# Will this change to a Trainium2 kernel pass its check?

The kernel runs 4 model parts in a row (deberta, vae, musicgen, opt350) on the 8 cores of one Trainium2 chip. It is written with Tile and Bass and kept as a source tree under src/, which a build step joins into one file. The check builds it, runs it in the instruction-level simulator with the race detector on, and compares the outputs with a reference. The source before the change passes.

## The change

~~~diff
--- a/src/deberta/attention.py
+++ b/src/deberta/attention.py
@@ -15,7 +15,7 @@
         self.wide, self.narrow = [env.banks("sa"), env.banks("sa")], env.banks("sb")
         self.early, self.late, self.acc = env.banks("t", BF), env.banks("t", BF), env.banks("o")
         self.c = {n: Counter(env.tc, f"att_{n}") for n in ("wide", "narrow", "half", "min", "exp", "early", "late", "copied", "lcopied", "product", "div", "inv", "store")}
-        self.tiles = [kt, v, *self.s, *self.p, *self.pt, *self.m, *self.low, self.inv, *self.wide, self.narrow, self.early, self.late, self.acc, *others]
+        self.tiles = [kt, v, *self.s, *self.p, *self.pt, *self.m, *self.low, self.inv, *self.wide, self.narrow, self.early, self.late, self.acc, env.consts.wide, *others]
     def scores_wide(self, u):
         c, pe, ps = self.c, self.env.nc.tensor, self.wide[u.i % 2]
         c["half"].wait(pe, u.i - 1)
@@ -87,6 +87,11 @@
         c["inv"].mark(dve.reciprocal(self.inv[:, :n], acc[:, :, E]))
         c["inv"].wait(dve, batch.number + 1)
         c["div"].mark(dve.tensor_tensor(out=self.m[batch.number % 2][:, :n, :], in0=acc[:, :, 0:E], in1=self.inv[:, :n].unsqueeze(2).to_broadcast([128, n, E]), op=ALU.mult))
+    def warm(self, n):
+        c, pe, wide = self.c, self.env.nc.tensor, self.env.consts.wide
+        c["min"].wait(pe, self.units)
+        for _ in range(n):
+            pe.matmul(self.wide[0][:, :512], lhsT=wide[:, :128], rhs=wide[:], start=True, stop=True)
     def store(self, batch):
         c, act = self.c, self.env.nc.scalar
         c["early"].wait(act, c["early"].n)
@@ -121,6 +126,8 @@
                     self.scores_narrow(ahead)
                 if behind:
                     self.copy_late(behind)
+                    if not now:
+                        self.warm(2)
                     self.product(behind)
                 if ended:
                     self.store(ended)
@@ -130,6 +137,8 @@
                 if behind and behind.slot == len(behind.batch.units) - 1:
                     ended = behind.batch
                     self.divide(ended, behind.i)
+                if not (now or behind):
+                    self.warm(4)
             early = [(self.c["store"], batches[main - 1].stored, [batches[0].send])]
             keys.update(done(self.c.values(), self.tiles + [batches[-1].send], early))
 class Batch:
--- a/src/deberta/layer.py
+++ b/src/deberta/layer.py
@@ -14,12 +14,14 @@
         inp, self.x, self.w = self.inputs, {}, {}
         inp.identify("act", "vector")
         self.bv, self.heads = inp.value_bias(), inp.head_vectors()
-        for name, i, n in (("", 2, 1), ("v", 3, 1), ("", 4, 2), ("k", 6, 2), ("q", 8, 2), ("", 0, 2)):
+        for name, i, n in (("", 2, 1), ("v", 3, 1), ("", 4, 2), ("k", 6, 2), ("q", 8, 2)):
             self.x |= inp.x_tiles(i, n)
             if name:
                 self.w[name] = inp.head_columns(name)
         inp.identify("sync")
-        self.tables = {n: inp.table(n) for n in "abr"}
+        self.tables = {"a": inp.table("a")}
+        self.x |= inp.x_tiles(0, 2)
+        self.tables |= {n: inp.table(n) for n in "br"}
     def load_rest(self):
         inp = self.inputs
         self.own_main, self.own_rest = inp.own_rows()
@@ -51,11 +53,12 @@
             else:
                 v.add(i - 1)
         k.add(768, 512)
+        inp.negate(self.tables["a"])
         for i in (0, 1):
             transpose_tile(env, xt, i, self.x[i])
             v.add(9 if i == 0 else 0)
+        self.q.rest()
         k.add(0, 256)
-        inp.negate(self.tables["a"])
         self.q.second()
         v.add(1)
         self.kt, self.v = k.t, v.v
@@ -63,7 +66,6 @@
             inp.negate(self.tables[n])
     def attend(self):
         env = self.env
-        self.q.rest()
         send, send_rest = env.arena("d_send"), env.arena("d_send_rest")
         self.mix_main, self.mix_rest = env.arena("d_mix"), env.arena("d_mix_rest")
         x = Exchange(env, [self.mix_main[:], self.mix_rest[:]], sems=2)
--- a/src/deberta/plan.py
+++ b/src/deberta/plan.py
@@ -10,7 +10,7 @@
     Buf("d_vec1", (128,), BF, "d_in", "d_in"),
     Buf("d_vec1T", (2,), F32, "d_in", "d_in"),
     Buf("d_bv", (128,), BF, "d_in", "d_in"),
-    Buf("d_qtmp", (512,), F32, "d_in", "d_att"),
+    Buf("d_qtmp", (512,), F32, "d_in", "d_in", 2),
     Buf("d_neg", (1,), F32, "d_in", "d_att"),
     Buf("d_pick", (2,), F32, "d_in", "d_att"),
     Buf("d_kT", (T,), BF, "d_in", "d_att"),
--- a/src/deberta/project.py
+++ b/src/deberta/project.py
@@ -25,7 +25,7 @@
     def __init__(self, env, w, bias, xt):
         nc = env.nc
         self.env, self.w, self.xt = env, w, xt
-        self.a, self.b, self.t = env.arena("d_qa"), env.arena("d_qb"), env.arena("d_qtmp")
+        self.a, self.b = env.arena("d_qa"), env.arena("d_qb")
         nc.gpsimd.memset(self.a[E:128, :], 0.0)
         nc.gpsimd.memset(self.b[0:E, :], 0.0)
         self.neg, self.pick = env.arena("d_neg"), env.arena("d_pick")
@@ -35,7 +35,7 @@
         out = self.a[0:E, lo : lo + n].rearrange("p (a b) -> p a b", b=128)
         self.env.nc.scalar.activation(out=out, in_=backwards(ps[0:E, :n]), func=ACT.Identity, bias=self.neg[0:E, :], scale=-SCALE)
     def _even(self, ps):
-        t = self.t[E:128, : ps.shape[1]].rearrange("p (a b) -> p a b", b=128)
+        t = self.env.arena("d_qtmp")[E:128, : ps.shape[1]].rearrange("p (a b) -> p a b", b=128)
         self.env.nc.vector.tensor_scalar(out=t, in0=backwards(ps), scalar1=self.pick[E:128, 0:1], scalar2=self.neg[E:128, :], op0=ALU.mult, op1=ALU.add)
         return t
     def _odd(self, ps, t, at):
~~~

## Review

The diff changes attention.py, layer.py, plan.py and project.py, all under src/deberta. What do the lines of attention.py show about the counters, the banks and the tiles list?

~~~text
$ cat -n src/deberta/attention.py | sed -n '1,80p'
1	from src.common.consts import EVEN, ODD
2	from src.common.counters import Counter, done
3	from src.common.env import ACT, ALU, BF
4	from src.deberta.config import E, MAIN0, RT, T
5	SPLIT = 4
6	class Unit:
7	    def __init__(self, head, q, bias):
8	        self.head, self.q, self.bias = head, q, bias
9	class Attention:
10	    def __init__(self, env, kt, v, others):
11	        self.env, self.kt, self.v = env, kt, v
12	        new = lambda n: [env.arena(n), env.arena(n)]
13	        self.s, self.p, self.pt, self.m = new("d_s"), new("d_p"), new("d_pT"), new("d_mixn")
14	        self.low, self.inv = new("d_low"), env.arena("d_inv")
15	        self.wide, self.narrow = [env.banks("sa"), env.banks("sa")], env.banks("sb")
16	        self.early, self.late, self.acc = env.banks("t", BF), env.banks("t", BF), env.banks("o")
17	        self.c = {n: Counter(env.tc, f"att_{n}") for n in ("wide", "narrow", "half", "min", "exp", "early", "late", "copied", "lcopied", "product", "div", "inv", "store")}
18	        self.tiles = [kt, v, *self.s, *self.p, *self.pt, *self.m, *self.low, self.inv, *self.wide, self.narrow, self.early, self.late, self.acc, *others]
19	    def scores_wide(self, u):
20	        c, pe, ps = self.c, self.env.nc.tensor, self.wide[u.i % 2]
21	        c["half"].wait(pe, u.i - 1)
22	        for at in (0, 512):
23	            last = pe.matmul(ps[:, at : at + 512], lhsT=u.q, rhs=self.kt[:, at : at + 512], start=True, stop=True)
24	        c["wide"].mark(last)
25	    def scores_narrow(self, u):
26	        c, pe = self.c, self.env.nc.tensor
27	        c["min"].wait(pe, u.i)
28	        c["narrow"].mark(pe.matmul(self.narrow[:, :256], lhsT=u.q, rhs=self.kt[:, 1024:1280], start=True, stop=True))
29	    def minimum(self, u):
30	        c, dve, s, low = self.c, self.env.nc.vector, self.s[u.i % 2], self.low[u.i % 2]
31	        args = dict(scale=1.0, op0=ALU.add, op1=ALU.min)
32	        c["exp"].wait(dve, u.i - 1)
33	        c["wide"].wait(dve, u.i + 1)
34	        first = dve.tensor_tensor_reduce(out=s[:, :1024], in0=self.wide[u.i % 2][:], in1=u.bias[:, :1024], scalar=3.0e38, accum_out=low[:, 0:1], **args)
35	        c["half"].mark(first)
36	        c["narrow"].wait(dve, u.i + 1)
37	        c["half"].wait(dve, u.i + 1)
38	        last = dve.tensor_tensor_reduce(out=s[:, 1024:], in0=self.narrow[:, :256], in1=u.bias[:, 1024:], scalar=low[:, 0:1], accum_out=low[:, 1:2], **args)
39	        c["min"].mark(last)
40	    def weights(self, u):
41	        c, act = self.c, self.env.nc.scalar
42	        c["late"].wait(act, u.i - 1)
43	        c["min"].wait(act, u.i + 1)
44	        c["exp"].mark(act.activation(out=self.p[u.i % 2][:], in_=self.s[u.i % 2][:], func=ACT.Exp, bias=self.low[u.i % 2][:, 1:2], scale=-1.0))
45	    def turn_early(self, u, ended):
46	        c, pe, ident, n = self.c, self.env.nc.tensor, self.env.consts.ident, u.i if u else self.units
47	        c["copied"].wait(pe, n)
48	        c["store"].wait(pe, c["store"].n)
49	        if u:
50	            c["exp"].wait(pe, u.i + 1)
51	            for r in range(SPLIT):
52	                last = pe.transpose(self.early[:, 128 * r : 128 * (r + 1)], self.p[u.i % 2][:, 128 * r : 128 * (r + 1)], ident[:])
53	        if ended:
54	            c["div"].wait(pe, ended.number + 1)
55	            for i, v in enumerate(ended.units):
56	                at = 128 * (SPLIT + i)
57	                last = pe.transpose(self.early[E * v.head : E * (v.head + 1), at : at + 128], self.m[ended.number % 2][:, i, :], ident[:])
58	        c["early"].mark(last)
59	    def turn_late(self, u):
60	        c, pe = self.c, self.env.nc.tensor
61	        c["lcopied"].wait(pe, u.i)
62	        for r in range(SPLIT, RT):
63	            last = pe.transpose(self.late[:, 128 * (r - SPLIT) : 128 * (r - SPLIT + 1)], self.p[u.i % 2][:, 128 * r : 128 * (r + 1)], self.env.consts.ident[:])
64	        c["late"].mark(last)
65	    def copy_early(self, u):
66	        c, dve = self.c, self.env.nc.vector
67	        c["early"].wait(dve, u.i + 1)
68	        c["product"].wait(dve, u.i - 1)
69	        c["copied"].mark(dve.tensor_copy(out=self.pt[u.i % 2][:, : 128 * SPLIT], in_=self.early[:, : 128 * SPLIT]))
70	    def copy_late(self, u):
71	        c, act = self.c, self.env.nc.scalar
72	        c["late"].wait(act, u.i + 1)
73	        c["product"].wait(act, u.i - 1)
74	        c["lcopied"].mark(act.copy(out=self.pt[u.i % 2][:, 128 * SPLIT :], in_=self.late[:, : 128 * (RT - SPLIT)]))
75	    def product(self, u):
76	        c, pe = self.c, self.env.nc.tensor
77	        c["div"].wait(pe, u.batch.number)
78	        c["copied"].wait(pe, u.i + 1)
79	        c["lcopied"].wait(pe, u.i + 1)
80	        for r in range(RT):
~~~

src/deberta/attention.py continues past line 80, with the unit loop into which warm is inserted. In what order does the loop call scores, copies, products, divide and store, and what does the critical section hand back at its end?

~~~text
$ cat -n src/deberta/attention.py | sed -n '81,158p'
81	            last = pe.matmul(self.acc[:, 65 * u.slot : 65 * u.slot + 65], lhsT=self.pt[u.i % 2][:, 128 * r : 128 * (r + 1)], rhs=self.v[:, r, u.head, :], start=r == 0, stop=r == RT - 1)
82	        c["product"].mark(last)
83	    def divide(self, batch, last_unit):
84	        c, dve, n = self.c, self.env.nc.vector, len(batch.units)
85	        c["product"].wait(dve, last_unit + 1)
86	        acc = self.acc[:, : 65 * n].rearrange("p (u c) -> p u c", c=65)
87	        c["inv"].mark(dve.reciprocal(self.inv[:, :n], acc[:, :, E]))
88	        c["inv"].wait(dve, batch.number + 1)
89	        c["div"].mark(dve.tensor_tensor(out=self.m[batch.number % 2][:, :n, :], in0=acc[:, :, 0:E], in1=self.inv[:, :n].unsqueeze(2).to_broadcast([128, n, E]), op=ALU.mult))
90	    def store(self, batch):
91	        c, act = self.c, self.env.nc.scalar
92	        c["early"].wait(act, c["early"].n)
93	        c["copied"].wait(act, c["copied"].n)
94	        for inst in batch.store(self.early[:, 128 * SPLIT :]):
95	            c["store"].mark(inst)
96	        batch.stored = c["store"].n
97	    def run(self, batches, main):
98	        flat, ended = [], None
99	        for number, b in enumerate(batches):
100	            b.number = number
101	            for slot, u in enumerate(b.units):
102	                u.i, u.slot, u.batch = len(flat), slot, b
103	                flat.append(u)
104	        self.units = len(flat)
105	        get = lambda i: flat[i] if 0 <= i < len(flat) else None
106	        keys = {}
107	        with self.env.tc.tile_critical(name="attention", done=keys):
108	            for i in range(-2, len(flat) + 2):
109	                ahead, following, now, behind = get(i + 2), get(i + 1), get(i), get(i - 1)
110	                if now:
111	                    self.weights(now)
112	                if following:
113	                    self.minimum(following)
114	                if ahead:
115	                    self.scores_wide(ahead)
116	                if now or ended:
117	                    self.turn_early(now, ended)
118	                if now:
119	                    self.copy_early(now)
120	                if ahead:
121	                    self.scores_narrow(ahead)
122	                if behind:
123	                    self.copy_late(behind)
124	                    self.product(behind)
125	                if ended:
126	                    self.store(ended)
127	                    ended = None
128	                if now:
129	                    self.turn_late(now)
130	                if behind and behind.slot == len(behind.batch.units) - 1:
131	                    ended = behind.batch
132	                    self.divide(ended, behind.i)
133	            early = [(self.c["store"], batches[main - 1].stored, [batches[0].send])]
134	            keys.update(done(self.c.values(), self.tiles + [batches[-1].send], early))
135	class Batch:
136	    def __init__(self, units, store, send):
137	        self.units, self.store, self.send = units, store, send
138	def forwards(x):
139	    return x.rearrange("p (a b) -> p a b", b=128)[:, :, ::-1]
140	def batches(env, q, tables, send, send_rest):
141	    ta, tb, tr = (tables[n] for n in "abr")
142	    act, col = env.nc.scalar, env.consts.col
143	    def store_a(first):
144	        return lambda ps: [act.copy(out=send[0:E, first : first + 4, :], in_=forwards(ps[0:E, :]))]
145	    def halves(out, src):
146	        return [act.activation(out=out(4 * h), in_=src, func=ACT.Copy, scale=col(mask, E, 128)) for h, mask in ((0, EVEN), (1, ODD))]
147	    def rest_rows(lo, hi, first, n):
148	        return send_rest[lo:hi, first : first + n, :].rearrange("p s t -> p (s t)").rearrange("p (a b) -> p a b", b=128)
149	    def store_b(ps):
150	        return halves(lambda first: send[E:128, first : first + 4, :], forwards(ps[E:128, :]))
151	    def store_rest(ps):
152	        a = act.copy(out=rest_rows(0, E, 0, 8), in_=forwards(ps[0:E, 0:256]))
153	        return [a, *halves(lambda first: rest_rows(E, 128, first, 4), forwards(ps[E:128, 256:384]))]
154	    a = [Unit(0, q.a[:, MAIN0 + 128 * k : MAIN0 + 128 * (k + 1)], ta[:, 896 - 128 * k : 896 - 128 * k + T]) for k in range(8)]
155	    b = [Unit(1, q.b[:, 128 * k : 128 * (k + 1)], tb[:, 384 - 128 * k : 384 - 128 * k + T]) for k in range(4)]
156	    rest = [Unit(0, q.a[:, 128 * k : 128 * (k + 1)], ta[:, 1152 - 128 * k : 1152 - 128 * k + T]) for k in range(2)]
157	    rest.append(Unit(1, q.b[:, 512:640], tr[:, 0:T]))
158	    return [Batch(a[0:4], store_a(0), send), Batch(b, store_b, send), Batch(a[4:8], store_a(4), send), Batch(rest, store_rest, send_rest)]
~~~

The diff moves q.rest, negate and x_tiles in src/deberta/layer.py. What is the full order of loads, projections and attention in that file?

~~~text
$ cat -n src/deberta/layer.py | sed -n '1,80p'
1	from src.common.env import ACT
2	from src.common.exchange import Collect, Exchange
3	from src.deberta.attention import Attention, batches
4	from src.deberta.config import KD, MAIN0, OWN_MAIN, OWN_REST, T
5	from src.deberta.inputs import Inputs
6	from src.deberta.mlp import Main
7	from src.deberta.project import Keys, Queries, Values, transpose_tile
8	from src.deberta.rest import Rest
9	class Layer:
10	    def __init__(self, env):
11	        self.env = env
12	        self.inputs = Inputs(env)
13	    def load_first(self):
14	        inp, self.x, self.w = self.inputs, {}, {}
15	        inp.identify("act", "vector")
16	        self.bv, self.heads = inp.value_bias(), inp.head_vectors()
17	        for name, i, n in (("", 2, 1), ("v", 3, 1), ("", 4, 2), ("k", 6, 2), ("q", 8, 2), ("", 0, 2)):
18	            self.x |= inp.x_tiles(i, n)
19	            if name:
20	                self.w[name] = inp.head_columns(name)
21	        inp.identify("sync")
22	        self.tables = {n: inp.table(n) for n in "abr"}
23	    def load_rest(self):
24	        inp = self.inputs
25	        self.own_main, self.own_rest = inp.own_rows()
26	        self.mlp_w = {"wo": inp.output_weight()}
27	        self.cols, self.vectors = inp.vectors()
28	        self.mlp_w["up"], self.mlp_w["down"] = inp.mlp_weights()
29	    def project(self):
30	        env, inp = self.env, self.inputs
31	        xt = env.arena("d_xT")
32	        for i in (2, 3):
33	            transpose_tile(env, xt, i, self.x[i])
34	        inp.arrange(self.w["v"])
35	        v = Values(env, self.w["v"], self.bv, xt)
36	        v.add(2)
37	        for i in (4, 5):
38	            transpose_tile(env, xt, i, self.x[i])
39	            v.add(i - 1)
40	        self.heads.turn()
41	        inp.arrange(self.w["k"])
42	        k = Keys(env, self.w["k"], self.heads["k"], xt)
43	        self.q = Queries(env, self.w["q"], self.heads["q"], xt)
44	        k.add(256, 512)
45	        v.add(5)
46	        for i in (6, 7, 8, 9):
47	            transpose_tile(env, xt, i, self.x[i])
48	            if i == 6:
49	                inp.arrange(self.w["q"])
50	                self.q.first()
51	            else:
52	                v.add(i - 1)
53	        k.add(768, 512)
54	        for i in (0, 1):
55	            transpose_tile(env, xt, i, self.x[i])
56	            v.add(9 if i == 0 else 0)
57	        k.add(0, 256)
58	        inp.negate(self.tables["a"])
59	        self.q.second()
60	        v.add(1)
61	        self.kt, self.v = k.t, v.v
62	        for n in "br":
63	            inp.negate(self.tables[n])
64	    def attend(self):
65	        env = self.env
66	        self.q.rest()
67	        send, send_rest = env.arena("d_send"), env.arena("d_send_rest")
68	        self.mix_main, self.mix_rest = env.arena("d_mix"), env.arena("d_mix_rest")
69	        x = Exchange(env, [self.mix_main[:], self.mix_rest[:]], sems=2)
70	        self.load_rest()
71	        att = Attention(env, self.kt, self.v, [self.q.a, self.q.b, *self.tables.values(), env.consts.ident, env.consts.rank])
72	        att.run(batches(env, self.q, self.tables, send, send_rest), 3)
73	        x.scatter(self.mix_main[:], send[:].rearrange("p s t -> p (s t)"), 0)
74	        x.scatter(self.mix_rest[:], send_rest[:].rearrange("p s t -> p (s t)"), 1)
75	        x.close()
76	        self.cols.turn()
77	        self.main = Main(env, self.mlp_w, self.cols, self.vectors)
78	        self.rest = Rest(env, self.mlp_w, self.cols)
79	        env.nc.scalar.preload_act_table(ACT.Gelu_apprx_tanh)
80	    def collect(self, rows):
~~~

The diff moves d_qtmp from the constructor into _even in src/deberta/project.py. Which instructions use that tile, and what do second and rest do?

~~~text
$ cat -n src/deberta/project.py | sed -n '1,66p'
1	from src.common.consts import EVEN, ODD
2	from src.common.env import ACT, ALU, BF, F32
3	from src.deberta.config import D, E, KD, MAIN0, RT, SCALE, T
4	def transpose_tile(env, xt, i, x):
5	    nc = env.nc
6	    ps = env.banks("t", BF, D)
7	    for k in range(KD):
8	        nc.tensor.transpose(ps[:, 128 * k : 128 * (k + 1)], x[:, 128 * k : 128 * (k + 1)], env.consts.ident[:])
9	    nc.vector.tensor_copy(out=xt[:, :, 128 * i : 128 * (i + 1)], in_=ps[:].rearrange("p (k t) -> p k t", k=KD))
10	def _project(env, w, xt, lo, n):
11	    ps = env.banks("m")
12	    for k in range(KD):
13	        env.nc.tensor.matmul(ps[:, :n], lhsT=w[:, k, 0:128], rhs=xt[:, k, lo : lo + n], start=k == 0, stop=k == KD - 1)
14	    return ps
15	def backwards(x):
16	    return x.rearrange("p (a b) -> p a b", b=128)[:, :, ::-1]
17	class Keys:
18	    def __init__(self, env, w, bias, xt):
19	        self.env, self.w, self.bias, self.xt = env, w, bias, xt
20	        self.t = env.arena("d_kT")
21	    def add(self, lo, n):
22	        ps = _project(self.env, self.w, self.xt, lo, n)
23	        self.env.nc.scalar.activation(out=self.t[:, lo : lo + n], in_=ps[:, :n], func=ACT.Identity, bias=self.bias, scale=1.0)
24	class Queries:
25	    def __init__(self, env, w, bias, xt):
26	        nc = env.nc
27	        self.env, self.w, self.xt = env, w, xt
28	        self.a, self.b, self.t = env.arena("d_qa"), env.arena("d_qb"), env.arena("d_qtmp")
29	        nc.gpsimd.memset(self.a[E:128, :], 0.0)
30	        nc.gpsimd.memset(self.b[0:E, :], 0.0)
31	        self.neg, self.pick = env.arena("d_neg"), env.arena("d_pick")
32	        nc.vector.tensor_scalar_mul(self.neg[:], bias, -SCALE)
33	        nc.vector.tensor_scalar_mul(self.pick[:], env.consts.rank[:, EVEN : ODD + 1], -SCALE)
34	    def _head_a(self, ps, lo, n):
35	        out = self.a[0:E, lo : lo + n].rearrange("p (a b) -> p a b", b=128)
36	        self.env.nc.scalar.activation(out=out, in_=backwards(ps[0:E, :n]), func=ACT.Identity, bias=self.neg[0:E, :], scale=-SCALE)
37	    def _even(self, ps):
38	        t = self.t[E:128, : ps.shape[1]].rearrange("p (a b) -> p a b", b=128)
39	        self.env.nc.vector.tensor_scalar(out=t, in0=backwards(ps), scalar1=self.pick[E:128, 0:1], scalar2=self.neg[E:128, :], op0=ALU.mult, op1=ALU.add)
40	        return t
41	    def _odd(self, ps, t, at):
42	        out = self.b[E:128, at : at + ps.shape[1]].rearrange("p (a b) -> p a b", b=128)
43	        self.env.nc.vector.scalar_tensor_tensor(out=out, in0=backwards(ps), scalar=self.pick[E:128, 1:2], in1=t, op0=ALU.mult, op1=ALU.add)
44	    def first(self):
45	        ps = _project(self.env, self.w, self.xt, MAIN0, 512)
46	        self._head_a(ps, MAIN0, 512)
47	        self.kept = self._even(ps[E:128, :])
48	    def second(self):
49	        ps = _project(self.env, self.w, self.xt, MAIN0 + 512, 512)
50	        self._head_a(ps, MAIN0 + 512, 512)
51	        self._odd(ps[E:128, :], self.kept, 0)
52	    def rest(self):
53	        ps = _project(self.env, self.w, self.xt, 0, 256)
54	        self._head_a(ps, 0, 256)
55	        self._odd(ps[E:128, 128:256], self._even(ps[E:128, 0:128]), 512)
56	class Values:
57	    def __init__(self, env, w, bias, xt):
58	        self.env, self.w, self.bias, self.xt = env, w, bias, xt
59	        self.v = env.arena("d_v")
60	        env.nc.vector.memset(self.v[:, :, :, E : E + 1], 1.0)
61	    def add(self, i):
62	        ps = self.env.banks("m")
63	        for k in range(KD):
64	            self.env.nc.tensor.matmul(ps[:, :128], lhsT=self.xt[:, k, 128 * i : 128 * (i + 1)], rhs=self.w[:, k, 0:128], start=k == 0, stop=k == KD - 1)
65	        pair = lambda x: x.rearrange("p (h e) -> p h e", h=2)
66	        self.env.nc.vector.tensor_add(out=self.v[:, i, :, 0:E], in0=pair(ps[:, :128]), in1=pair(self.bias[:]))
~~~

The diff shortens d_qtmp to the d_in phase with an added 2 in src/deberta/plan.py. Which buffers and phases does the plan hold?

~~~text
$ cat -n src/deberta/plan.py | sed -n '1,46p'
1	from src.common.arena import Buf
2	from src.common.env import BF, F32
3	from src.deberta.config import D, KD, KF, OWN_MAIN, OWN_REST, RT, T
4	from src.deberta.inputs import WA, WB, WR
5	BUFFERS = [
6	    Buf("d_x", (2, D), BF, "d_in", "d_in", 6),
7	    Buf("d_xT", (KD, T), BF, "d_in", "d_att"),
8	    *(Buf(f"d_w{n}", (KD, 192), BF, "d_in", "d_in") for n in "kv"),
9	    Buf("d_wq", (KD, 192), BF, "d_in", "d_att"),
10	    Buf("d_vec1", (128,), BF, "d_in", "d_in"),
11	    Buf("d_vec1T", (2,), F32, "d_in", "d_in"),
12	    Buf("d_bv", (128,), BF, "d_in", "d_in"),
13	    Buf("d_qtmp", (512,), F32, "d_in", "d_att"),
14	    Buf("d_neg", (1,), F32, "d_in", "d_att"),
15	    Buf("d_pick", (2,), F32, "d_in", "d_att"),
16	    Buf("d_kT", (T,), BF, "d_in", "d_att"),
17	    Buf("d_qa", (T,), BF, "d_in", "d_att"),
18	    Buf("d_qb", (640,), BF, "d_in", "d_att"),
19	    Buf("d_v", (RT, 2, 65), BF, "d_in", "d_att"),
20	    *(Buf(f"d_bias_{n}", (w,), BF, "d_in", "d_att") for n, w in (("a", WA), ("b", WB), ("r", WR))),
21	    Buf("d_s", (T,), F32, "d_att", "d_att", 2),
22	    Buf("d_p", (T,), BF, "d_att", "d_att", 2),
23	    Buf("d_pT", (T,), BF, "d_att", "d_att", 2),
24	    Buf("d_low", (2,), F32, "d_att", "d_att", 2),
25	    Buf("d_inv", (4,), F32, "d_att", "d_att"),
26	    Buf("d_mixn", (4, 64), BF, "d_att", "d_att", 2),
27	    Buf("d_send", (8, OWN_MAIN), BF, "d_att", "d_att"),
28	    Buf("d_send_rest", (8, OWN_REST), BF, "d_att", "d_att"),
29	    Buf("d_mix", (8, OWN_MAIN), BF, "d_att", "d_mlp"),
30	    Buf("d_mix_rest", (8, OWN_REST), BF, "d_att", "d_mlp"),
31	    Buf("d_own", (D,), BF, "d_in", "d_mlp"),
32	    Buf("d_own_rest", (D,), BF, "d_in", "d_mlp"),
33	    Buf("d_wo", (8, D), BF, "d_in", "d_mlp"),
34	    Buf("d_up", (KD, KF * 128), BF, "d_in", "v2"),
35	    Buf("d_down", (KF, D), BF, "d_in", "v3"),
36	    Buf("d_vec2", (128,), BF, "d_in", "d_att"),
37	    Buf("d_vec2T", (60,), F32, "d_att", "v3"),
38	    Buf("d_rows", (2, D), BF, "d_in", "d_mlp"),
39	    Buf("dm_t", (D,), BF, "d_mlp", "v1"),
40	    Buf("dm_x1T", (KD, OWN_MAIN), BF, "d_mlp", "d_mlp"),
41	    Buf("dm_hid", (KF, OWN_MAIN), BF, "d_mlp", "d_mlp"),
42	    Buf("dm_y", (D,), BF, "v1", "v3"),
43	    *(Buf(f"dr_{n}", (KD, OWN_REST), t, "d_mlp", "v3") for n, t in (("z", F32), ("c", F32), ("w", BF), ("x1T", BF), ("yT", BF))),
44	    Buf("dr_hid", (KF, OWN_REST), BF, "v1", "v3"),
45	    Buf("dr_y", (D,), BF, "v2", "m1"),
46	]
~~~

plan.py line 1 imports Buf from src/common/arena.py, likely the place where buffers get their bytes. How are the phases and the count of 2 turned into offsets and tile pools?

~~~text
$ cat -n src/common/arena.py | sed -n '1,50p'
1	from concourse import mybir
2	from src.common.env import F32
3	ALIGN = 32
4	class Buf:
5	    def __init__(self, name, cols, dtype, first, last, bufs=1):
6	        self.name, self.cols, self.dtype, self.bufs = name, tuple(cols), dtype, bufs
7	        self.first, self.last = first, last
8	        n = mybir.dt.size(dtype)
9	        for c in self.cols:
10	            n *= c
11	        self.slot = -(-n // ALIGN) * ALIGN
12	        self.size = self.slot * bufs
13	def place(bufs, stages, limit):
14	    at = {s: i for i, s in enumerate(stages)}
15	    span = {b.name: (at[b.first], at[b.last]) for b in bufs}
16	    assert len(span) == len(bufs), "two buffers share a name"
17	    order = sorted(bufs, key=lambda b: (-(b.size * (1 + span[b.name][1] - span[b.name][0])), -b.size, b.name))
18	    placed, offsets = [], {}
19	    for b in order:
20	        lo, hi = span[b.name]
21	        busy = sorted((o, o + n) for o, n, l, h in placed if l <= hi and lo <= h)
22	        offset = 0
23	        for a, z in busy:
24	            if a - offset >= b.size:
25	                break
26	            offset = max(offset, z)
27	        assert offset + b.size <= limit, f"no room for {b.name}: {b.size} bytes from {offset}, limit {limit}"
28	        placed.append((offset, b.size, lo, hi))
29	        offsets[b.name] = offset
30	    return offsets
31	def peaks(bufs, stages):
32	    at = {s: i for i, s in enumerate(stages)}
33	    return {s: sum(b.size for b in bufs if at[b.first] <= i <= at[b.last]) for i, s in enumerate(stages)}
34	class Arena:
35	    def __init__(self, env, pool, bufs, stages, limit):
36	        self.pool, self.env = pool, env
37	        self.bufs = {b.name: b for b in bufs}
38	        self.offsets = place(bufs, stages, limit)
39	        self.top = max(self.offsets[b.name] + b.size for b in bufs)
40	    def __call__(self, name):
41	        b = self.bufs[name]
42	        return self.pool.tile([128, *b.cols], b.dtype, name=name, offset=self.offsets[name], bufs=b.bufs)
43	class Banks:
44	    BANK = 2048
45	    def __init__(self, pool, roles):
46	        self.pool, self.roles = pool, roles
47	    def __call__(self, role, dtype=F32, cols=None):
48	        first, width, slots = self.roles[role]
49	        cols = cols or width * self.BANK // mybir.dt.size(dtype)
50	        return self.pool.tile([128, cols], dtype, name=f"ps_{role}", tag=f"ps_{role}", offset=first * self.BANK, bufs=slots)
~~~

Attention.run lines 108-132 start at i = -2, where now and behind are both absent, so the added warm(4) likely also runs at i = -2 and i = -1, before most minimums. What does Counter.wait emit for a count not yet marked?

~~~text
$ cat -n src/common/counters.py | sed -n '1,16p'
1	class Counter:
2	    def __init__(self, tc, name):
3	        self.sem, self.n, self.seen = tc.alloc_semaphore(name), 0, {}
4	    def mark(self, inst):
5	        inst.then_inc(self.sem, 1)
6	        self.n += 1
7	        return self.n
8	    def wait(self, engine, n):
9	        if n > self.seen.get(id(engine), 0):
10	            self.seen[id(engine)] = n
11	            engine.wait_ge(self.sem, n)
12	def done(counters, tiles, early=()):
13	    out = {(c.sem, c.n): list(tiles) for c in counters}
14	    for c, n, some in early:
15	        out[(c.sem, n)] = out.get((c.sem, n), []) + list(some)
16	    return out
~~~

Counter.wait emits wait_ge with the full count at once: at i = -2 warm waits for min 15, a self-wait cycle candidate. Still open: PE order, x tile order, the tiles list. The diff adds env.consts.wide to the critical section's tiles and reads it in warm, with lhsT wide[:, :128] and rhs wide[:]. Is that tile defined in consts.py, with what shape, type and contents?

~~~text
$ cat -n src/common/consts.py | sed -n '1,52p'
1	import numpy as np
2	import concourse.bass as bass
3	from concourse.masks import make_identity
4	from src.common.arena import Buf
5	from src.common.env import ALU, BF, F32
6	EVEN, ODD, LEFT_OK, RIGHT_OK, FIRST = 0, 1, 2, 3, 4
7	SEL_LEFT, SEL_RIGHT, SEL_OWN = 8, 16, 24
8	WIDTH = 32
9	def rank_table():
10	    t = np.zeros((8, WIDTH), np.float32)
11	    for r in range(8):
12	        t[r, EVEN], t[r, ODD] = float(r % 2 == 0), float(r % 2)
13	        t[r, LEFT_OK], t[r, RIGHT_OK] = float(r > 0), float(r < 7)
14	        t[r, FIRST] = float(r == 0)
15	        if r > 0:
16	            t[r, SEL_LEFT + r - 1] = 1.0
17	        if r < 7:
18	            t[r, SEL_RIGHT + r + 1] = 1.0
19	        t[r, SEL_OWN + r] = 1.0
20	    return t
21	def make_flip(nc, t):
22	    nc.gpsimd.memset(t[:], 0.0)
23	    nc.gpsimd.affine_select(out=t[:], in_=t[:], pattern=[[1, 128]], compare_op=ALU.not_equal, fill=1.0, base=-127, channel_multiplier=1)
24	class Consts:
25	    def __init__(self, env):
26	        nc, new = env.nc, env.arena
27	        self.wide = new("c_wide")
28	        nc.vector.memset(self.wide[:], 0.0)
29	        self.ident, self.identf, self.flip = new("c_ident"), new("c_identf"), new("c_flip")
30	        make_identity(nc, self.ident[:])
31	        make_identity(nc, self.identf[:])
32	        make_flip(nc, self.flip)
33	        self.one, self.ones = new("c_one"), new("c_ones")
34	        self.onesf = new("c_onesf")
35	        nc.gpsimd.memset(self.onesf[:], 1.0)
36	        self.minus_half, self.rank = new("c_half"), new("c_rank")
37	        self.row = new("c_row")
38	        nc.vector.memset(self.row[:], 1.0)
39	        nc.vector.memset(self.one[:], 1.0)
40	        nc.vector.memset(self.ones[:], 1.0)
41	        nc.vector.memset(self.minus_half[:], -0.5)
42	        table = nc.inline_tensor(rank_table(), name="rank_table")
43	        nc.gpsimd.dma_start(out=self.rank[:], in_=table[bass.ds(nc.gpsimd.partition_id(), 1), :].to_broadcast([128, WIDTH]))
44	    def warm(self, env, n):
45	        ps = env.banks("w")
46	        for _ in range(n):
47	            env.nc.tensor.matmul(ps[:, :512], lhsT=self.wide[:, :128], rhs=self.wide[:], start=True, stop=True)
48	    def col(self, i, lo=0, hi=128):
49	        return self.rank[lo:hi, i : i + 1]
50	def buffers(first, last):
51	    sizes = (("ident", 128, BF), ("identf", 128, F32), ("flip", 128, BF), ("one", 1, F32), ("row", 128, BF), ("wide", 512, BF), ("ones", 128, BF), ("onesf", 128, F32), ("half", 1, F32), ("rank", WIDTH, F32))
52	    return [Buf(f"c_{name}", (n,), dtype, first, last) for name, n, dtype in sizes]
~~~

The diff moves x_tiles(0, 2) behind table a in layer.py, with six slots of d_x. What do inputs.py lines show of the queues, the slots and the engines that load x tiles and tables?

~~~text
$ cat -n src/deberta/inputs.py | sed -n '1,80p'
1	import concourse.bass as bass
2	from src.common.env import ACT
3	from src.common.stream import Columns
4	from src.deberta.config import BIAS_W, D, E, KD, KF, MAIN0, OWN_MAIN, OWN_REST
5	WA, WB, WR = 2432, 1664, 1280
6	class Ids:
7	    def __init__(self, engine):
8	        self.pid = engine.partition_id()
9	        self.g, self.half = self.pid // 2, self.pid % 2
10	        self.head_a, self.head_b = self.g * 3 + self.half * 2, self.g * 3 + 1
11	class Inputs:
12	    def __init__(self, env):
13	        self.env, self.nc, self.queue = env, env.nc, env.nc.scalar
14	    def x_tiles(self, i, n=1):
15	        t = self.env.arena("d_x")
16	        src = self.env.ins["deberta_x"][128 * i : 128 * (i + n), :].rearrange("(a p) d -> p a d", p=128)
17	        self.env.stream.load([t], [(t[:, :n, :], src)])
18	        return {i + j: t[:, j, :] for j in range(n)}
19	    def identify(self, *engines):
20	        for name in engines:
21	            setattr(self, name, Ids({"sync": self.nc.sync, "act": self.queue, "vector": self.nc.vector}[name]))
22	    def head_columns(self, name):
23	        src = self.env.ins[f"deberta_w_{name}"].rearrange("(k p) n -> p k n", p=128)
24	        t = self.env.arena(f"d_w{name}")
25	        self.env.stream.load([t], [(t[:], src)])
26	        return t
27	    def arrange(self, t):
28	        self.nc.vector.tensor_copy(out=t[:, :, 0:E], in_=t[:, :, bass.ds(self.vector.half * 128, E)])
29	    def head_vectors(self):
30	        c = Columns(self.env, "d_vec1", 2)
31	        for n in "kq":
32	            b = self.env.ins[f"deberta_b_{n}"]
33	            c.add_halves(n, b[bass.ds(self.act.half * 128, E)], b[E : 2 * E])
34	        c.load(self.queue)
35	        return c
36	    def value_bias(self):
37	        b = self.env.ins["deberta_b_v"]
38	        t = self.env.arena("d_bv")
39	        halves = (b[bass.ds(self.act.half * 128, E)], b[E : 2 * E])
40	        self.env.stream.load([t], [(t[:, E * i : E * (i + 1)], h.unsqueeze(0).to_broadcast([128, E])) for i, h in enumerate(halves)], self.queue)
41	        return t
42	    def table(self, name):
43	        bias, ids = self.env.ins["deberta_pos_bias"].flatten(), self.sync
44	        head, shift, width = {
45	            "a": (ids.head_a, 0, WA), "b": (ids.head_b, 512 - ids.half * 512, WB), "r": (ids.head_b, 1152 - ids.half * 128, WR),
46	        }[name]
47	        at = bias[bass.ds(head * BIAS_W + shift, 1)]
48	        t = self.env.arena(f"d_bias_{name}")
49	        self.env.stream.load([t], [(t[:], bass.AP(at.tensor, at.offset, [[1, 128], [1, width]]))])
50	        return t
51	    def negate(self, t):
52	        self.nc.scalar.activation(out=t[:], in_=t[:], func=ACT.Copy, scale=-1.0)
53	    def own_rows(self):
54	        x = self.env.ins["deberta_x"]
55	        main, rest = self.env.arena("d_own"), self.env.arena("d_own_rest")
56	        self.env.stream.load([main, rest], [
57	            (main[:], x[bass.ds(self.sync.pid * OWN_MAIN + MAIN0, OWN_MAIN), :]),
58	            (rest[:OWN_REST, :], x[bass.ds(self.sync.pid * OWN_REST, OWN_REST), :]),
59	        ])
60	        return main, rest
61	    def output_weight(self):
62	        t = self.env.arena("d_wo")
63	        heads = self.env.ins["deberta_w_o"].rearrange("(g h e) n -> e g h n", g=4, h=3)
64	        at = t[:].rearrange("p (g q) n -> p g q n", q=2)
65	        copies = []
66	        for q in range(2):
67	            copies += [(at[0:E, :, q, :], heads[:, :, 2 * q, :]), (at[E:128, :, q, :], heads[:, :, 1, :])]
68	        self.env.stream.load([t], copies)
69	        return t
70	    def vectors(self):
71	        env, ins = self.env, self.env.ins
72	        c, rows = Columns(env, "d_vec2", 60), env.arena("d_rows")
73	        for n in ("b_up", "g_a", "b_a", "g_m", "b_m", "b_o", "b_down"):
74	            c.add(n, ins[f"deberta_{n}"])
75	        c.load()
76	        env.stream.load([rows], [(rows[0:1, i, :], ins[f"deberta_{n}"].unsqueeze(0)) for i, n in enumerate(("b_o", "b_down"))])
77	        return c, rows
78	    def mlp_weights(self):
79	        up, down = self.env.arena("d_up"), self.env.arena("d_down")
80	        src = self.env.ins["deberta_w_up"].rearrange("(k p) n -> p k n", p=128)
~~~

Attention.run puts the loop inside tile_critical with manual counters. Where does the documentation speak of tile_critical and deadlock?

~~~text
$ grep -rnE 'tile_critical|[Dd]eadlock' docs
(library or docs, not printed)
~~~

The grep in docs pointed to docs/trainium-docs/programming-models/02-tile.md line 118 for critical sections and 206 for written order. How does Tile treat waits inside such a body?

~~~text
$ cat -n docs/trainium-docs/programming-models/02-tile.md | sed -n '112,175p'
(library or docs, not printed)
~~~

The layer moves x_tiles(0, 2) behind table a on the stream's queue. What do stream.py lines show of that queue, and can one load block another?

~~~text
$ cat -n src/common/stream.py | sed -n '1,48p'
1	from src.common.env import BF
2	RING = 24
3	class Stream:
4	    def __init__(self, env):
5	        self.env = env
6	        self.sems = [env.tc.alloc_semaphore(f"load_{i}") for i in range(RING)]
7	        self.count = 0
8	    def load(self, tiles, copies, queue=None):
9	        env = self.env
10	        sem = self.sems[self.count % RING]
11	        self.count += 1
12	        queue = queue or env.nc.sync
13	        with env.tc.tile_critical(name=f"load{self.count}", done={(sem, 16 * len(copies)): list(tiles)}):
14	            for out, in_ in copies:
15	                queue.dma_start(out=out, in_=in_).then_inc(sem, 16)
16	    def hold(self, t):
17	        sync = self.env.nc.sync
18	        sync.keepalive_nop([sync.lower_ap(t)])
19	def rows_first(env, name, ap, queue=None):
20	    t = env.arena(name)
21	    env.stream.load([t], [(t[:], ap.rearrange("(k p) n -> p k n", p=128))], queue)
22	    return t
23	class Columns:
24	    def __init__(self, env, name, rows):
25	        self.env, self.name, self.rows, self.at, self.used = env, name, rows, {}, 0
26	        self.tile, self.copies = env.arena(name), []
27	    def add(self, key, vec):
28	        n = vec.shape[0] // 128
29	        self.at[key] = (self.used, n)
30	        self.copies.append((self.tile[self.used : self.used + n, :], vec.rearrange("(k p) -> k p", p=128)))
31	        self.used += n
32	        assert self.used <= self.rows
33	    def add_halves(self, key, first, second):
34	        self.at[key] = (self.used, 1)
35	        for h, vec in enumerate((first, second)):
36	            self.copies.append((self.tile[self.used : self.used + 1, 64 * h : 64 * (h + 1)], vec.unsqueeze(0)))
37	        self.used += 1
38	    def load(self, queue=None):
39	        self.env.stream.load([self.tile], self.copies, queue)
40	    def turn(self):
41	        env, n = self.env, self.used
42	        ps = env.banks("t", BF, 128)
43	        env.nc.tensor.transpose(ps[:, :n], self.tile[:n, :], env.consts.ident[:n, :n])
44	        self.t = env.arena(self.name + "T")
45	        env.nc.vector.tensor_copy(out=self.t[:, :n], in_=ps[:, :n])
46	    def __getitem__(self, key):
47	        lo, n = self.at[key]
48	        return self.t[:, lo : lo + n]
~~~

Counter.wait is unclamped, at counters.py line 11. The min wait for 15 therefore already sits in the trace at i = -2. Placement of the two-slot d_qtmp was not worked out offset by offset and stays open. Does the changed kernel stop on that wait?

## Verdict

1. Alterations: table a loads before x tiles 0 and 1, q.rest runs in project, d_qtmp has two slots in d_in alone, and warm adds matmuls.
2. Loads: plan.py line 6 gives d_x six slots for six x_tiles calls. stream.py lines 13-15 hold no written wait for another load.
3. d_qtmp: first keeps one tile (project.py line 47), rest now takes the second slot before second reads the kept one. Two slots suffice. Its offset in arena.place was not computed; lack of room is open.
4. The product-side warm(2) runs at i = 15, after the last minimum has been traced. It writes wide[0], whose readers the min wait covers. c_wide is written at consts.py line 28 and listed in the section's tiles.
5. Main risk: the loop begins at i = -2 (attention.py line 108). There now is get(-2) and behind is get(-3), both None, so warm(4) runs. self.units is 4 + 4 + 4 + 3 = 15 (lines 154-158). Counter.wait emits wait_ge of min 15 on the tensor engine at once, after the scores of unit 0 only.
6. minimum(1) on the vector engine waits for wide 2 (line 33), marked by scores_wide(1) at i = -1, behind that wait on the tensor engine. Thus min stops at 1. Only lines 39 and 24 mark min and wide, so nothing else releases either engine: deadlock.

Forecast: deadlock.

## The check

~~~text
tile_stack_deberta_vae_musicgen_opt350.py: 39 modules, 1950 lines
E   concourse.bass_interp.DeadlockException: Deadlock detected!
Core 0 deadlocked waiting for Sem139 (att_store), sem=0 is_ge 4 in I-20788
Core 0 deadlocked waiting for Sem130 (att_min), sem=1 is_ge 15 in I-538
Core 0 deadlocked waiting for Sem127 (att_wide), sem=1 is_ge 2 in I-556
Core 0 deadlocked waiting for Sem130 (att_min), sem=1 is_ge 2 in I-20784
Core 0 deadlocked waiting for Sem125 (collective_0_88), sem=0 is_ge 16 in I-1229
(cores stuck: [0, 1, 2, 3, 4, 5, 6, 7]; every core's waits and its program are in check.log)
1 failed
~~~

## Finding the cause

The run stopped as traced: the tensor engine waits for att_min 15 in I-538 while att_min is 1, and the vector engine waits for att_wide 2. A warm at i = 16 alone would leave matmuls behind the last mark. What do the docs say of order between matmuls into one bank?

~~~text
$ grep -rnE 'matmuls? .*(in order|same bank|one PSUM bank|one bank)|race detector' docs/trainium-docs
(library or docs, not printed)
~~~

The check's output named I-538 as the blocked wait for att_min 15. Which instructions does check.log print for att_min and att_wide waits, and on which engines do they stand?

~~~text
$ grep -rnE 'att_min|att_wide|I-538|I-556' check.log
20: Core 0 deadlocked waiting for Sem130 (att_min), sem=1 is_ge 15 in instruction I-538
21: Core 0 deadlocked waiting for Sem127 (att_wide), sem=1 is_ge 2 in instruction I-556
22: Core 0 deadlocked waiting for Sem130 (att_min), sem=1 is_ge 2 in instruction I-20784
70: I-539:  PE Matmult no_sync_deps=[I-538] out=[dt.float32@ps_sa_526_set:[[1024, 128], [1, 512]]] in=[dt.bfloat16@c_wide_185_set:[[512, 128], [1, 512]], dt.bfloat16@c_wide_185_set:[[512, 128], [1, 128]]] start_tensor_calc=True stop_tensor_calc=True tile_size=(128, 128) tile_position=(0, 0)  layer=timed_kernel
74: I-548:  PE Matmult no_sync_deps=[I-547] out=[dt.float32@ps_sa_527_set+512:[[1024, 128], [1, 512]]] in=[dt.bfloat16@d_kT_290_set+512:[[1280, 128], [1, 512]], dt.bfloat16@d_qa_291_set+384:[[1280, 128], [1, 128]]] start_tensor_calc=True stop_tensor_calc=True tile_size=(128, 128) tile_position=(0, 0)  update:S[att_wide
82: I-557: DVE TENSOR_TENSOR_REDUCE_ADD_MIN no_sync_deps=[I-556] wait:S[load_1]>=64 out=[dt.float32@d_s_516_set:[[1280, 128], [1, 1024]], dt.float32@d_low_524_set:[[2, 128], [1, 1]]] in=[dt.float32@ps_sa_527_set:[[1024, 128], [1, 1024]], dt.bfloat16@d_bias_a_165_set+768:[[2432, 128], [1, 1024]], 30000000000000000000000
86: I-38321: DVE ISA out=[dt.float32@d_low_524_set+1:[[2, 128], [1, 1]]] isa_opcode=247 dst_element_count=1 dtype=10 negated=False num_active_channels=128 dst_mem_pattern={'start_addr': {'addr_immediate': 164324}, 'step_elem': [1], 'num_elem': [1]}  update:S[att_min]++1 layer=timed_kernel
88: I-563:  PE Matmult no_sync_deps=[I-562] out=[dt.float32@ps_sa_526_set+512:[[1024, 128], [1, 512]]] in=[dt.bfloat16@d_kT_290_set+512:[[1280, 128], [1, 512]], dt.bfloat16@d_qa_291_set+512:[[1280, 128], [1, 128]]] start_tensor_calc=True stop_tensor_calc=True tile_size=(128, 128) tile_position=(0, 0)  update:S[att_wide
107: I-582: DVE TENSOR_TENSOR_REDUCE_ADD_MIN no_sync_deps=[I-581] wait:S[att_wide]>=3 out=[dt.float32@d_s_515_set:[[1280, 128], [1, 1024]], dt.float32@d_low_523_set:[[2, 128], [1, 1]]] in=[dt.float32@ps_sa_526_set:[[1024, 128], [1, 1024]], dt.bfloat16@d_bias_a_165_set+640:[[2432, 128], [1, 1024]], 300000000000000000000
111: I-38323: DVE ISA out=[dt.float32@d_low_523_set+1:[[2, 128], [1, 1]]] isa_opcode=247 dst_element_count=1 dtype=10 negated=False num_active_channels=128 dst_mem_pattern={'start_addr': {'addr_immediate': 164292}, 'step_elem': [1], 'num_elem': [1]}  update:S[att_min]++1 layer=timed_kernel
113: I-588:  PE Matmult no_sync_deps=[I-587] out=[dt.float32@ps_sa_527_set+512:[[1024, 128], [1, 512]]] in=[dt.bfloat16@d_kT_290_set+512:[[1280, 128], [1, 512]], dt.bfloat16@d_qa_291_set+640:[[1280, 128], [1, 128]]] start_tensor_calc=True stop_tensor_calc=True tile_size=(128, 128) tile_position=(0, 0)  update:S[att_wid
[cut]
~~~

Matmuls placed after the last counter mark would be unmarked when the tiles in done count as finished. Which lines of the library's race detection decide whether two accesses of the same engine count as ordered?

~~~text
$ grep -rnE 'RaceCondition|same.engine|in.order.*(PE|engine)' lib/concourse/bass_interp.py
(library or docs, not printed)
~~~

Perhaps src/common/pipeline.py also holds a critical section with counters. Does that file end its body with marked instructions, or leave tensor-engine work unmarked?

~~~text
$ cat -n src/common/pipeline.py | sed -n '1,20p'
1	from src.common.counters import Counter, done
2	class Group:
3	    def __init__(self, products, evacuate, engine):
4	        self.products, self.evacuate, self.engine = products, evacuate, engine
5	def run(env, name, groups, banks, tiles):
6	    nc, made = env.nc, Counter(env.tc, name + "_made")
7	    engines = list({id(g.engine): g.engine for g in groups}.values())
8	    out = {id(e): Counter(env.tc, f"{name}_out{i}") for i, e in enumerate(engines)}
9	    freed, keys = [], {}
10	    with env.tc.tile_critical(name=name, done=keys):
11	        for i, g in enumerate(groups):
12	            ps = banks[i % len(banks)]
13	            if i >= len(banks):
14	                counter, n = freed[i - len(banks)]
15	                counter.wait(nc.tensor, n)
16	            made.mark(g.products(ps))
17	            made.wait(g.engine, i + 1)
18	            counter = out[id(g.engine)]
19	            freed.append((counter, counter.mark(g.evacuate(ps))))
20	        keys.update(done([made, *out.values()], [*banks, *tiles]))
~~~

docs/trainium-docs/memories/02-psum.md gives the PSUM bank conflict report for accesses by two different engines that nothing orders, in the same bank and quadrant. The interpreter lines did not show whether one engine's accesses count as ordered. pipeline.py line 16 marks what each group's products call returns. A warm behind the last early mark would go unmarked, so it belongs ahead of the last transposes. Does a guard on ended without now cure the run?

The message names att_min at 1, awaited at 15 by the tensor engine in I-538, and att_wide at 1, awaited at 2 by the vector engine in I-556. In check.log, the PE matmul I-539 writes ps_sa, reads c_wide and names I-538 in no_sync_deps, so I-538 is the wait ahead of the first matmul of warm. The added guard "if not (now or behind)" is true at i = -2 too, as the loop starts with now = get(-2) and behind = get(-3), both None. There warm waits for self.units = 15 minimums. The second minimum needs scores_wide(1), traced at i = -1 and thus behind that wait on the tensor engine. The guard line set it off. After store clears ended, it would also put the tail matmuls behind the last marked transposes.

~~~diff
--- a/src/deberta/attention.py
+++ b/src/deberta/attention.py
@@ -137,7 +137,7 @@
                 if behind and behind.slot == len(behind.batch.units) - 1:
                     ended = behind.batch
                     self.divide(ended, behind.i)
-                if not (now or behind):
+                if ended and not now:
                     self.warm(4)
             early = [(self.c["store"], batches[main - 1].stored, [batches[0].send])]
             keys.update(done(self.c.values(), self.tiles + [batches[-1].send], early))
~~~

The kernel likely passes. The four matmuls run once, at i = 15, after the divide is traced and while the tensor engine would wait for div. All 15 minimums are traced by then, so the min wait can be met, and the early mark of the last transposes follows them.

~~~text
tile_stack_deberta_vae_musicgen_opt350.py: 39 modules, 1950 lines
Relative error of output 0 in the simulator: 3.900e-03
Relative error of output 1 in the simulator: 4.738e-03
Relative error of output 2 in the simulator: 5.710e-03
Relative error of output 3 in the simulator: 1.147e-02
1 passed
~~~

## Why

In src/deberta/attention.py the added guard "if not (now or behind)" also holds at i = -2, where both are None, so warm put a wait for att_min 15 on the tensor engine. The second minimum needs att_wide 2, marked by scores_wide(1), which is traced at i = -1, behind that wait. The run stopped with att_min at 1 awaiting 15 in I-538 and att_wide at 1 awaiting 2 in I-556. With "if ended and not now" the kernel passed; that edit dropped the calls at i = -2 and -1 and moved the one at i = 16 to 15, so the pass does not isolate these effects. In the passing orders the tensor-engine counter waits in Attention.run asked for counts already traced; the failing order asked for 15 minimums before any was traced.

Read before the verdict: src/deberta/attention.py:1-80, src/deberta/attention.py:81-158, src/deberta/layer.py:1-80, src/deberta/project.py:1-66, src/deberta/plan.py:1-46, src/common/arena.py:1-50, src/common/counters.py:1-16, src/common/consts.py:1-52, src/deberta/inputs.py:1-80, docs/trainium-docs/programming-models/02-tile.md:112-175, src/common/stream.py:1-48.
